# Will this change to a Trainium2 kernel pass its check?

The kernel runs 3 model parts in a row (bitnet, griffin, tinyllama) on the 8 cores of one Trainium2 chip. It is written with Tile and Bass and kept as a source tree under src/, which a build step joins into one file. The check builds it, runs it in the instruction-level simulator with the race detector on, and compares the outputs with a reference. The source before the change passes.

## The change

~~~diff
--- a/src/griffin/gates.py
+++ b/src/griffin/gates.py
@@ -23,32 +23,28 @@
         nc.scalar.activation(t["keep"], t["tr"], AF.Exp, scale=c, bias=c)
         nc.vector.scalar_tensor_tensor(t["minus"], t["keep"], -1.0, t["keep"], op0=OP.mult, op1=OP.mult)
         nc.vector.tensor_scalar(t["left"], t["minus"], 1.0, FLOOR, op0=OP.add, op1=OP.max)
-    def root(self):
-        self.k.nc.scalar.activation(self.t["root"], self.t["left"], AF.Sqrt)
-    def feed(self, psi, u):
+    def gate(self, psi, u):
         nc, t, i = self.k.nc, self.t, self.i
-        nc.vector.scalar_tensor_tensor(t["g1"], t["root"], 0.5, u, op0=OP.mult, op1=OP.mult)
         nc.scalar.activation(t["ti"], psi, AF.Tanh, scale=0.5, bias=self.half[:, 2 + i : 3 + i])
-        nc.vector.scalar_tensor_tensor(t["feed"], t["ti"], 1.0, t["g1"], op0=OP.add, op1=OP.mult)
+        nc.vector.scalar_tensor_tensor(t["g1"], t["ti"], 1.0, u, op0=OP.add, op1=OP.mult)
     def trail(self, out):
-        self.k.nc.vector.tensor_tensor_scan(out, self.t["keep"], self.t["feed"], 0.0, op0=OP.mult, op1=OP.add)
+        nc, t = self.k.nc, self.t
+        nc.scalar.activation(t["root"], t["left"], AF.Sqrt)
+        nc.vector.scalar_tensor_tensor(t["feed"], t["g1"], 0.5, t["root"], op0=OP.mult, op1=OP.mult)
+        nc.vector.tensor_tensor_scan(out, t["keep"], t["feed"], 0.0, op0=OP.mult, op1=OP.add)
 def recurrence(k, ex, gathered, chunks, wr, wi, u, side, prepared):
     (first, rest), mine = chunk_sources(chunks), k.tile("g_z_mine")
-    outputs = [Output(k.arena.bank("ri")[:, 0:T], w, c) for w in (wr, wi) for c in OWN_COLUMNS]
-    gates = [Gates(k, i, prepared) for i in range(2)]
-    for out in outputs[:2]:
+    outputs = [[Output(k.arena.bank("ri")[:, 0:T], w, c) for w in (wr, wi)] for c in OWN_COLUMNS]
+    for out in outputs[0]:
         out.add(k, first, False)
-    for n in range(2):
-        outputs[n].add(k, rest, True)
-        gates[n].keep(outputs[n].view)
-    for gate in gates:
-        gate.root()
-    load_table(k, 1, AF.Gelu_apprx_tanh)
-    for i in range(2):
-        outputs[2 + i].add(k, first + rest, True)
-        gates[i].feed(outputs[2 + i].view, u[i])
-        trail = k.tile(f"g_trail{i}")
-        gates[i].trail(trail[:])
+    for i, (keep, gate) in enumerate(outputs):
+        gates, trail = Gates(k, i, prepared), k.tile(f"g_trail{i}")
+        keep.add(k, first + rest if i else rest, True)
+        gates.keep(keep.view)
+        gate.add(k, first + rest if i else rest, True)
+        gates.gate(gate.view, u[i])
+        gates.trail(trail[:])
+        load_table(k, 1 + i, AF.Gelu_apprx_tanh if i else AF.Exp)
         k.nc.vector.tensor_tensor(mine[:, i, :], trail[:], side[i][:], op=OP.mult)
         ex.gather(gathered[i][:], mine[:, i, :])
 
--- a/src/griffin/plan.py
+++ b/src/griffin/plan.py
@@ -14,7 +14,7 @@
     *weight_plan("g_wd", 32, OWN, 2, 5, 10),
     ("g_rate", [P, 2], F32, 3, 7),
     ("g_half_b", [P, 4], F32, 3, 7),
-    *[(f"g_table{i}", [P, 1], F32, 6, 9) for i in range(2)],
+    *[(f"g_table{i}", [P, 1], F32, 6, 9) for i in range(3)],
     *[(f"g_sq{i}", [P, T], BF, 5, 6) for i in TWO],
     *[(f"g_x{i}", [P, 8, 1, T], BF, 5, 8) for i in TWO],
     ("g_row", [1, T], F32, 5, 6),
--- a/src/windows.py
+++ b/src/windows.py
@@ -1,13 +1,13 @@
 START, AFTER_MIX, IN_UP, IN_DOWN, IN_BRANCHES, IN_GATES, IN_OUT, IN_UP2, IN_PROJECT = range(9)
 WINDOWS = [
     ["b_wk", "b_wv", "b_wq", "b_wo"],
-    ["b_wg:4"],
-    ["b_wg:1", "b_wu", "b_wd"],
-    ["g_wu", "g_wy:1"],
-    ["g_wy:1", "g_wr"],
-    ["g_wi", "g_wo", "g_wg:2"],
-    ["g_wg:2"],
-    ["g_wup", "g_wd"],
+    ["b_wg"],
+    ["b_wu", "g_wu:1", "b_wd"],
+    ["g_wu:1", "g_wy:1"],
+    ["g_wy:1", "g_wr", "g_wi:1"],
+    ["g_wi:1", "g_wg:3", "g_wo"],
+    ["g_wg:1", "g_wup:1"],
+    ["g_wup:3", "g_wd"],
     ["t_wk", "t_wv", "t_wq", "t_kp_raw", "t_vp_raw", "t_wo", "b_ws"],
 ]
 LANDED = range(IN_UP, len(WINDOWS))
~~~

## Review

The diff rewrites the order of outputs, activations and table loads in src/griffin/gates.py. In that hunk, how do Gates, Output, load_table and chunk_sources connect, and which arena bank does every Output get?

~~~text
$ cat -n src/griffin/gates.py | sed -n '1,60p'
1	from src.common.base import AF, OP
2	from src.common.linear import Output
3	from src.griffin.config import OWN_COLUMNS, T, chunk_sources
4	FLOOR = 2.0**-100
5	def prepare(k):
6	    nc = k.nc
7	    rate, half = k.tile("g_rate"), k.tile("g_half_b")
8	    nc.scalar.activation(rate[:], k.vectors.both("griffin_rate"), AF.Softplus)
9	    nc.vector.tensor_scalar(rate[:], rate[:], -4.0, None, op0=OP.mult)
10	    for n, name in enumerate(("griffin_b_r", "griffin_b_i")):
11	        nc.vector.tensor_scalar(half[:, 2 * n : 2 * n + 2], k.vectors.both(name), 0.5, None, op0=OP.mult)
12	    return rate, half
13	def load_table(k, n, func):
14	    out = k.tile(f"g_table{n}")
15	    k.nc.scalar.activation(out[:], k.consts.ones32[:, 0:1], func)
16	class Gates:
17	    def __init__(self, k, i, prepared):
18	        self.k, self.i, (self.rate, self.half) = k, i, prepared
19	        self.t = {n: k.tile(f"g_{n}{i}")[:] for n in ("tr", "ti", "keep", "minus", "left", "root", "g1", "feed")}
20	    def keep(self, psr):
21	        nc, t, c, i = self.k.nc, self.t, self.rate[:, self.i : self.i + 1], self.i
22	        nc.scalar.activation(t["tr"], psr, AF.Tanh, scale=0.5, bias=self.half[:, i : i + 1])
23	        nc.scalar.activation(t["keep"], t["tr"], AF.Exp, scale=c, bias=c)
24	        nc.vector.scalar_tensor_tensor(t["minus"], t["keep"], -1.0, t["keep"], op0=OP.mult, op1=OP.mult)
25	        nc.vector.tensor_scalar(t["left"], t["minus"], 1.0, FLOOR, op0=OP.add, op1=OP.max)
26	    def root(self):
27	        self.k.nc.scalar.activation(self.t["root"], self.t["left"], AF.Sqrt)
28	    def feed(self, psi, u):
29	        nc, t, i = self.k.nc, self.t, self.i
30	        nc.vector.scalar_tensor_tensor(t["g1"], t["root"], 0.5, u, op0=OP.mult, op1=OP.mult)
31	        nc.scalar.activation(t["ti"], psi, AF.Tanh, scale=0.5, bias=self.half[:, 2 + i : 3 + i])
32	        nc.vector.scalar_tensor_tensor(t["feed"], t["ti"], 1.0, t["g1"], op0=OP.add, op1=OP.mult)
33	    def trail(self, out):
34	        self.k.nc.vector.tensor_tensor_scan(out, self.t["keep"], self.t["feed"], 0.0, op0=OP.mult, op1=OP.add)
35	def recurrence(k, ex, gathered, chunks, wr, wi, u, side, prepared):
36	    (first, rest), mine = chunk_sources(chunks), k.tile("g_z_mine")
37	    outputs = [Output(k.arena.bank("ri")[:, 0:T], w, c) for w in (wr, wi) for c in OWN_COLUMNS]
38	    gates = [Gates(k, i, prepared) for i in range(2)]
39	    for out in outputs[:2]:
40	        out.add(k, first, False)
41	    for n in range(2):
42	        outputs[n].add(k, rest, True)
43	        gates[n].keep(outputs[n].view)
44	    for gate in gates:
45	        gate.root()
46	    load_table(k, 1, AF.Gelu_apprx_tanh)
47	    for i in range(2):
48	        outputs[2 + i].add(k, first + rest, True)
49	        gates[i].feed(outputs[2 + i].view, u[i])
50	        trail = k.tile(f"g_trail{i}")
51	        gates[i].trail(trail[:])
52	        k.nc.vector.tensor_tensor(mine[:, i, :], trail[:], side[i][:], op=OP.mult)
53	        ex.gather(gathered[i][:], mine[:, i, :])
~~~

Lines 35-41 and 13-15 show four Outputs from arena.bank("ri") and load_table writing g_table{n}; the bank's placement is not shown. The diff also adds a third g_table entry and regroups WINDOWS. Where are banks, g_table, load_table, chunk_sources and the windows defined and used?

~~~text
$ grep -rnE 'bank\(|"ri"|g_table|load_table|chunk_sources|OWN_COLUMNS|WINDOWS|LANDED|IN_[A-Z]+|AFTER_MIX' src
src/griffin/gates.py:3:from src.griffin.config import OWN_COLUMNS, T, chunk_sources
src/griffin/gates.py:13:def load_table(k, n, func):
src/griffin/gates.py:14:    out = k.tile(f"g_table{n}")
src/griffin/gates.py:36:    (first, rest), mine = chunk_sources(chunks), k.tile("g_z_mine")
src/griffin/gates.py:37:    outputs = [Output(k.arena.bank("ri")[:, 0:T], w, c) for w in (wr, wi) for c in OWN_COLUMNS]
src/griffin/gates.py:46:    load_table(k, 1, AF.Gelu_apprx_tanh)
src/griffin/config.py:7:OWN_COLUMNS = [slice(i, OWN, 2) for i in range(2)]
src/griffin/config.py:9:def chunk_sources(chunks):
src/griffin/layer.py:8:from src.windows import IN_GATES, IN_OUT, IN_PROJECT, IN_UP2
src/griffin/layer.py:19:    w.window(IN_GATES, u[0][:, 0, 0, :])
src/griffin/layer.py:20:    gates.load_table(k, 0, AF.Exp)
src/griffin/layer.py:25:    w.window(IN_OUT, z[0][:, 0, 0, :])
src/griffin/layer.py:31:    w.window(IN_UP2, handover.chunks[0][:, 0, 0, :])
src/griffin/layer.py:37:    w.window(IN_PROJECT, hidden[2][:, 0, 0, :])
src/griffin/plan.py:17:    *[(f"g_table{i}", [P, 1], F32, 6, 9) for i in range(2)],
src/griffin/ffn.py:4:from src.griffin.config import HIDDEN_COLUMNS, OWN_COLUMNS, T, chunk_sources
src/griffin/ffn.py:14:    outputs = [Output(k.arena.bank("go")[:, 0:T], weights, OWN_COLUMNS[i]) for i in range(2)]
src/griffin/ffn.py:15:    waves(k, outputs, chunk_sources(chunks), 1, done)
src/griffin/ffn.py:28:    first, rest = chunk_sources(chunks)
src/griffin/ffn.py:29:    banks = [k.arena.bank("gu") for _ in range(6)]
src/griffin/ffn.py:55:    outputs = [Output(k.arena.bank("gd")[:, 0:T], weights, OWN_COLUMNS[i]) for i in range(2)]
src/griffin/ffn.py:56:    waves(k, outputs, chunk_sources(chunks), 3, finish)
src/griffin/branches.py:3:from src.griffin.config import OWN_COLUMNS, T, chunk_sources
src/griffin/branches.py:33:    nc, (first, rest) = k.nc, chunk_sources(chunks)
src/griffin/branches.py:34:    outputs = [Output(k.arena.bank("uy")[:, 0:T], w, OWN_COLUMNS[i]) for w in (wu, wy) for i in range(2)]
src/windows.py:1:START, AFTER_MIX, IN_UP, IN_DOWN, IN_BRANCHES, IN_GATES, IN_OUT, IN_UP2, IN_PROJECT = range(9)
src/windows.py:2:WINDOWS = [
src/windows.py:13:LANDED = range(IN_UP, len(WINDOWS))
src/schedule.py:22:from src.windows import LANDED, WINDOWS
src/schedule.py:23:PLAN = [*consts.PLAN, *warm.PLAN, *landed_plan(LANDED), *vectors.plan(VECTOR_ROWS), *BITNET, *GRIFFIN, *TINYLLAMA]
src/schedule.py:53:            k.stream = Stream(k, LOADS, WINDOWS)
src/banks.py:21:    "ri": (1, 2, 3, 4),
src/inputs.py:3:GRIFFIN_VECTORS = [f"griffin_{n}" for n in ("b_y", "b_u", "rate", "b_r", "b_i", "b_o", "g_m")]
src/inputs.py:4:GRIFFIN_WEIGHTS = [f"griffin_{n}" for n in ("w_y", "w_u", "w_r", "w_i", "w_o", "w_mgate", "w_mup", "w_mdown")]
src/inputs.py:8:    columns = [f"bitnet_{n}" for n in ("w_gate", "w_up")] + GRIFFIN_WEIGHTS
src/inputs.py:11:        **{n: (SHARD,) for n in (*GRIFFIN_VECTORS, "tinyllama_g_a")},
src/inputs.py:18:    sources += [([n], row_of(ins[n][:])) for n in (*GRIFFIN_VECTORS, "tinyllama_g_a")]
src/common/warm.py:9:    ps = k.arena.bank("warm")
src/common/arena.py:35:    def bank(self, name: str, dtype=F32):
src/common/arena.py:41:        return self.bank(name, BF)
(63 lines in all)
~~~

The grep put "ri" at src/banks.py:21 on banks 1-4, g_table at plan.py:17, and the windows in layer.py:19-37. Following layer.py from there: what is pre-opened before recurrence, in which order run windows, gathers and gates, and where do u, side and chunks come from?

~~~text
$ cat -n src/griffin/layer.py | sed -n '1,50p'
1	from src.common.base import AF
2	from src.common.exchange import exchange
3	from src.common.handover import HandOver
4	from src.common.norms import Rstd
5	from src.common.warm import keep_warm
6	from src.griffin import branches, ffn, gates
7	from src.griffin.config import D
8	from src.windows import IN_GATES, IN_OUT, IN_PROJECT, IN_UP2
9	def run(k, y0, handover, rates, conv, last_output, send_next):
10	    w, x = k.stream, [y0[:, i, :] for i in range(2)]
11	    u, z = ([k.tile(f"g_{n}{i}") for i in range(2)] for n in "uz")
12	    keep_warm(k, 2.5)
13	    for tiles, engine in ((range(10), "dve"), (range(10, 16), "act")):
14	        branches.gain_weights(k, w["g_wu"], tiles, engine)
15	    branches.gain_weights(k, w["g_wy"], range(8), "act")
16	    with exchange(k, u) as ex:
17	        rstd = Rstd(k, "g_n1", handover.rows, D)
18	        own_u, side = branches.branches(k, ex, u, handover.chunks, rstd, w["g_wu"], w["g_wy"], conv)
19	    w.window(IN_GATES, u[0][:, 0, 0, :])
20	    gates.load_table(k, 0, AF.Exp)
21	    with exchange(k, [*z, last_output.tails]) as ex:
22	        last_output.send(ex)
23	        last_output.turn(0)
24	        gates.recurrence(k, ex, z, u, w["g_wr"], w["g_wi"], own_u, side, rates)
25	    w.window(IN_OUT, z[0][:, 0, 0, :])
26	    last_output.turn(1)
27	    keep_warm(k, 2.0)
28	    handover = HandOver(k, ("g_sq1_", "g_x1g", "g_row1", "g_rows1"), 2)
29	    with exchange(k, handover.outs) as ex:
30	        x1 = ffn.output_projection(k, ex, handover, z, w["g_wo"], x)
31	    w.window(IN_UP2, handover.chunks[0][:, 0, 0, :])
32	    hidden = [k.tile(f"g_hid{i}") for i in range(4)]
33	    keep_warm(k, 3.0)
34	    with exchange(k, hidden) as ex:
35	        started = ffn.start_up(k, handover.chunks, Rstd(k, "g_n2", handover.rows, D), w["g_wg"], w["g_wup"])
36	        ffn.finish_up(k, ex, hidden, handover.chunks, started, w["g_wup"])
37	    w.window(IN_PROJECT, hidden[2][:, 0, 0, :])
38	    gathered = k.tile("t_x")
39	    keep_warm(k, 3.0)
40	    with exchange(k, [gathered]) as ex:
41	        y = ffn.down(k, hidden, w["g_wd"], x1)
42	        send_next(ex, gathered, y)
43	    return y, gathered
~~~

The diff changes the g_table count in plan.py, which output takes which bank, and the windows in which some weight parts are loaded. In plan.py, which numbers stand behind g_wu, g_wi, g_wg, g_wup and the Gates tiles?

~~~text
$ cat -n src/griffin/plan.py | sed -n '1,60p'
1	from src.common.base import BF, F32, P
2	from src.common.norms import rstd_plan
3	from src.common.stream import weight_plan
4	from src.griffin.config import OWN, OWN_HIDDEN, T
5	TWO, FOUR = range(2), range(4)
6	PLAN = [
7	    *weight_plan("g_wu", 16, OWN, 2, 2, 6),
8	    *weight_plan("g_wy", 16, OWN, 2, 2, 6),
9	    *weight_plan("g_wr", 16, OWN, 2, 3, 7),
10	    *weight_plan("g_wi", 16, OWN, 2, 3, 7),
11	    *weight_plan("g_wo", 16, OWN, 2, 3, 8),
12	    *weight_plan("g_wg", 16, OWN_HIDDEN, 4, 4, 9),
13	    *weight_plan("g_wup", 16, OWN_HIDDEN, 4, 5, 9),
14	    *weight_plan("g_wd", 32, OWN, 2, 5, 10),
15	    ("g_rate", [P, 2], F32, 3, 7),
16	    ("g_half_b", [P, 4], F32, 3, 7),
17	    *[(f"g_table{i}", [P, 1], F32, 6, 9) for i in range(2)],
18	    *[(f"g_sq{i}", [P, T], BF, 5, 6) for i in TWO],
19	    *[(f"g_x{i}", [P, 8, 1, T], BF, 5, 8) for i in TWO],
20	    ("g_row", [1, T], F32, 5, 6),
21	    ("g_rows", [8, T], F32, 5, 6),
22	    *rstd_plan("g_n1", T, 6, 6),
23	    *[(f"g_side_in{i}", [P, T], F32, 6, 6) for i in TWO],
24	    *[(f"g_side{i}", [P, T], F32, 6, 7) for i in TWO],
25	    ("g_bias", [P, 2], F32, 3, 6),
26	    *[(f"g_wide{i}", [P, T + 3], F32, 3, 6) for i in TWO],
27	    *[(f"g_conv{i}_{j}", [P, T], F32, 6, 7) for i in TWO for j in FOUR],
28	    ("g_u_mine", [P, 2, T], BF, 6, 7),
29	    *[(f"g_u{i}", [P, 8, 1, T], BF, 6, 7) for i in TWO],
30	    *[(f"g_{n}{i}", [P, T], F32, 7, 7) for i in TWO for n in ("tr", "ti", "keep", "minus", "left", "root", "g1", "feed", "trail")],
31	    ("g_z_mine", [P, 2, T], BF, 6, 8),
32	    *[(f"g_z{i}", [P, 8, 1, T], BF, 6, 8) for i in TWO],
33	    *[(f"g_x1_{i}", [P, T], F32, 8, 10) for i in TWO],
34	    *[(f"g_x1_mine{i}", [P, T], BF, 8, 9) for i in TWO],
35	    *[(f"g_sq1_{i}", [P, T], BF, 8, 8) for i in TWO],
36	    *[(f"g_x1g{i}", [P, 8, 1, T], BF, 8, 9) for i in TWO],
37	    ("g_row1", [1, T], F32, 8, 9),
38	    ("g_rows1", [8, T], F32, 8, 9),
39	    *rstd_plan("g_n2", T, 9, 9),
40	    *[(f"g_h_{n}{i}", [P, T], F32, 9, 9) for n in "abc" for i in FOUR],
41	    *[(f"g_hid_mine{i}", [P, T], BF, 9, 10) for i in FOUR],
42	    *[(f"g_hid{i}", [P, 8, 1, T], BF, 9, 10) for i in FOUR],
43	    ("g_y", [P, 2, T], BF, 10, 12),
44	    ("g_y_mine", [P, 2, OWN], BF, 11, 12),
45	    ("g_y_all", [P, 8, 2, OWN], BF, 11, 13),
46	]
~~~

The grep showed schedule.py:53 building Stream from LOADS and WINDOWS, which the diff regroups. Where are the stream class, weight_plan and the window method defined, and who uses them?

~~~text
$ grep -rnE 'class |Stream|weight_plan|landed|def window|LOADS|\.window\(' src
src/griffin/gates.py:16:class Gates:
src/griffin/layer.py:19:    w.window(IN_GATES, u[0][:, 0, 0, :])
src/griffin/layer.py:25:    w.window(IN_OUT, z[0][:, 0, 0, :])
src/griffin/layer.py:31:    w.window(IN_UP2, handover.chunks[0][:, 0, 0, :])
src/griffin/layer.py:37:    w.window(IN_PROJECT, hidden[2][:, 0, 0, :])
src/griffin/plan.py:3:from src.common.stream import weight_plan
src/griffin/plan.py:7:    *weight_plan("g_wu", 16, OWN, 2, 2, 6),
src/griffin/plan.py:8:    *weight_plan("g_wy", 16, OWN, 2, 2, 6),
src/griffin/plan.py:9:    *weight_plan("g_wr", 16, OWN, 2, 3, 7),
src/griffin/plan.py:10:    *weight_plan("g_wi", 16, OWN, 2, 3, 7),
src/griffin/plan.py:11:    *weight_plan("g_wo", 16, OWN, 2, 3, 8),
src/griffin/plan.py:12:    *weight_plan("g_wg", 16, OWN_HIDDEN, 4, 4, 9),
src/griffin/plan.py:13:    *weight_plan("g_wup", 16, OWN_HIDDEN, 4, 5, 9),
src/griffin/plan.py:14:    *weight_plan("g_wd", 32, OWN, 2, 5, 10),
src/griffin/weights.py:2:LOADS = [
src/schedule.py:10:from src.common.stream import Stream, landed_plan
src/schedule.py:23:PLAN = [*consts.PLAN, *warm.PLAN, *landed_plan(LANDED), *vectors.plan(VECTOR_ROWS), *BITNET, *GRIFFIN, *TINYLLAMA]
src/schedule.py:24:LOADS = [*bitnet_weights.LOADS, *griffin_weights.LOADS, *tinyllama_weights.LOADS]
src/schedule.py:53:            k.stream = Stream(k, LOADS, WINDOWS)
src/common/handover.py:4:class HandOver:
src/common/section.py:1:class Section:
src/common/arena.py:4:class Entry:
src/common/arena.py:25:class Arena:
src/common/gated.py:2:class Job:
src/common/stream.py:4:def weight_plan(name, tiles, columns, parts, born, dies):
src/common/stream.py:6:def landed_plan(windows):
src/common/stream.py:7:    return [(f"landed{n}", [1, 8], BF, 0, 99) for n in windows]
src/common/stream.py:11:class Weight:
src/common/stream.py:16:class Stream:
src/common/stream.py:38:    def window(self, n, after=None, sent=None):
src/common/stream.py:45:            tile = self.k.tile(f"landed{n}")
src/common/consts.py:13:class Consts:
src/common/vectors.py:9:class Vectors:
src/common/linear.py:2:class Output:
src/common/exchange.py:13:class Exchange:
src/common/norms.py:28:class Rstd:
src/common/kernel.py:2:class Rank:
src/common/kernel.py:15:class Kernel:
src/tinyllama/plan.py:2:from src.common.stream import weight_plan
src/tinyllama/plan.py:5:    *weight_plan("t_wq", 16, 512, 2, 9, 11),
(59 lines in all)
~~~

plan.py:7-14 shows the parts and lifetimes of the weights, layer.py:19-37 the IN_GATES, IN_OUT, IN_UP2 and IN_PROJECT windows, and the grep placed Stream at src/common/stream.py:16. How does window split a name with ":n", and which semaphore does its DMA count?

~~~text
$ cat -n src/common/stream.py | sed -n '1,70p'
1	from src.common.base import BF, P
2	from src.common.exchange import reads_gathered
3	RING = 24
4	def weight_plan(name, tiles, columns, parts, born, dies):
5	    return [(f"{name}_{i}", [P, n, columns], BF, born, dies) for i, (_, n) in enumerate(cut(tiles, parts))]
6	def landed_plan(windows):
7	    return [(f"landed{n}", [1, 8], BF, 0, 99) for n in windows]
8	def cut(tiles, parts):
9	    step = -(-tiles // parts)
10	    return [(first, min(step, tiles - first)) for first in range(0, tiles, step)]
11	class Weight:
12	    def __init__(self, tiles, step):
13	        self.tiles, self.step = tiles, step
14	    def __call__(self, tile, columns=slice(None)):
15	        return self.tiles[tile // self.step][:, tile % self.step, columns]
16	class Stream:
17	    def __init__(self, k, loads, windows):
18	        self.k, self.done, self.count = k, {}, 0
19	        self.sems = [k.tc.alloc_semaphore(f"stream{i}") for i in range(RING)]
20	        self.loads, self.windows = dict(loads), windows
21	        assert set(self.loads) == {n.partition(":")[0] for w in windows for n in w}
22	    def issue(self, tile, pairs, reads=(), queue=None):
23	        k, sem = self.k, self.sems[self.count % RING]
24	        self.count += 1
25	        with k.tc.tile_critical(name=f"load{self.count}", done={(sem, 16 * len(pairs)): [t[:] for t in (tile, *reads)]}):
26	            for out, in_ in pairs:
27	                (queue or k.nc.sync).dma_start(out=out, in_=in_).then_inc(sem, 16)
28	    def load(self, item):
29	        name, _, count = item.partition(":")
30	        makers = self.loads[name](self.k)
31	        weight = self.done.setdefault(name, Weight([], 0))
32	        first = len(weight.tiles)
33	        for i in range(first, first + int(count) if count else len(makers)):
34	            tile = self.k.tile(f"{name}_{i}")
35	            self.issue(tile, makers[i](tile))
36	            weight.tiles.append(tile)
37	            weight.step = weight.tiles[0].shape[1]
38	    def window(self, n, after=None, sent=None):
39	        if sent is not None:
40	            tile = self.k.arena.made[sent]
41	            at = (slice(0, 1), *[0] * (len(tile.shape) - 2), slice(0, 8))
42	            source = self.k.zeros if tile.dtype == BF else self.k.consts.ones32
43	            self.k.nc.sync.dma_start(out=tile[at], in_=source[0:1, 0:8])
44	        if after is not None:
45	            tile = self.k.tile(f"landed{n}")
46	            reads_gathered(self.k, self.k.nc.sync.dma_start(out=tile[:], in_=after[0:1, 0:8]))
47	        for item in self.windows[n]:
48	            self.load(item)
49	    def __getitem__(self, name: str):
50	        return self.done[name]
51	def by_rows(pieces, parts, pattern="(k p) c -> p k c", **sizes):
52	    views = [(at, v.rearrange(pattern, **(sizes or dict(p=P))), v.shape[1]) for at, v in pieces]
53	    def part(first, n):
54	        return lambda tile: [(tile[:, :, at : at + width], v[:, first : first + n, :]) for at, v, width in views]
55	    return [part(first, n) for first, n in cut(views[0][1].shape[1], parts)]
56	def sliced(weight, parts):
57	    return lambda k: by_rows([(0, k.ins[weight][:, :])], parts)
58	def grouped(weight, group, parts, run=None):
59	    def load_short(k):
60	        view = k.ins[weight].rearrange("(r p i) c -> i p r c", p=P, i=group)
61	        def part(first, n):
62	            at = [(i, slice(c, c + run)) for i in range(group) for c in range(0, view.shape[3], run)]
63	            return lambda tile: [(tile[:, i::group, c], view[i, :, first : first + n, c]) for i, c in at]
64	        return [part(first, n) for first, n in cut(view.shape[2], parts)]
65	    def load(k):
66	        view = k.ins[weight].rearrange("(r p i) c -> p r (i c)", p=P, i=group)
67	        ranks = view.shape[1]
68	        def part(first, n):
69	            return lambda tile: [(tile[:].rearrange("p (r i) c -> p r (i c)", i=group), view[:, first : first + n])]
70	        return [part(first, n) for first, n in cut(ranks, parts)]
~~~

The grep put arena.bank in src/common/arena.py:35 and the "ri" banks at banks.py:21; memory placement of the third g_table and of weights goes through the same file. How does the arena place tiles and banks, and can two live tiles share bytes?

~~~text
$ cat -n src/common/arena.py | sed -n '1,60p'
1	from src.common.base import BF, F32, P, size_of
2	LIMIT = 207 * 1024
3	BANK_BYTES = 2048
4	class Entry:
5	    def __init__(self, name, shape, dtype, born, dies):
6	        self.name, self.shape, self.dtype, self.born, self.dies = name, list(shape), dtype, born, dies
7	        size = size_of(dtype)
8	        for n in shape[1:]:
9	            size *= n
10	        self.size = -(-size // 32) * 32
11	        self.offset = None
12	def place(entries: list[Entry], limit: int = LIMIT) -> int:
13	    top, done = 0, []
14	    for e in sorted(entries, key=lambda e: (-e.size, e.born, e.name)):
15	        spot = 0
16	        for other in sorted((o for o in done if o.born <= e.dies and e.born <= o.dies), key=lambda o: o.offset):
17	            if other.offset - spot >= e.size:
18	                break
19	            spot = max(spot, other.offset + other.size)
20	        e.offset = spot
21	        done.append(e)
22	        top = max(top, spot + e.size)
23	    assert top <= limit, f"SBUF plan needs {top} bytes a partition, {limit} are there"
24	    return top
25	class Arena:
26	    def __init__(self, sbuf, psum, entries: list[tuple], banks: dict[str, tuple]):
27	        self.sbuf, self.psum, self.banks, self.uses, self.made = sbuf, psum, banks, {}, {}
28	        self.entries = {e[0]: Entry(*e) for e in entries}
29	        assert len(self.entries) == len(entries), "two entries of one name"
30	        self.top = place(list(self.entries.values()))
31	    def tile(self, name: str):
32	        e = self.entries.pop(name)
33	        self.made[name] = tile = self.sbuf.tile(e.shape, e.dtype, name=name, tag=name, offset=e.offset)
34	        return tile
35	    def bank(self, name: str, dtype=F32):
36	        n = self.uses[name] = self.uses.get(name, -1) + 1
37	        bank = self.banks[name][n % len(self.banks[name])]
38	        shape = [P, BANK_BYTES // size_of(dtype)]
39	        return self.psum.tile(shape, dtype, name=f"{name}_{n}", tag=f"{name}_{bank}", offset=bank * BANK_BYTES)
40	    def half(self, name: str):
41	        return self.bank(name, BF)
42	def usage(entries) -> list[int]:
43	    return [sum(e.size for e in entries if e.born <= s <= e.dies) for s in range(14)]
~~~

gates.py:37 and branches.py:34 both construct Outputs from arena banks, and own_u and side reach recurrence from branches.branches (layer.py:18). Which tiles, banks, weights and activation functions does that file use before the gates?

~~~text
$ cat -n src/griffin/branches.py | sed -n '1,75p'
1	from src.common.base import AF, OP, P
2	from src.common.linear import Output
3	from src.griffin.config import OWN_COLUMNS, T, chunk_sources
4	def prepare(k):
5	    v, bias, total = k.nc.vector, k.vectors.both("griffin_b_u"), k.tile("g_bias")
6	    wide = [k.tile(f"g_wide{i}") for i in range(2)]
7	    v.tensor_tensor(total[:], k.vectors.both("griffin_taps0"), k.vectors.both("griffin_taps1"), op=OP.add)
8	    for j in (2, 3):
9	        v.tensor_tensor(total[:], total[:], k.vectors.both(f"griffin_taps{j}"), op=OP.add)
10	    v.tensor_tensor(total[:], total[:], bias, op=OP.mult)
11	    for i in range(2):
12	        v.tensor_scalar(wide[i][:, 0:3], k.vectors("griffin_b_u", i).to_broadcast([P, 3]), -1.0, None, op0=OP.mult)
13	    return total, wide
14	def gain_weights(k, weights, tiles, engine):
15	    for tile in tiles:
16	        view, gain = weights(tile), k.vectors(f"griffin_g_a{tile // 2}", tile % 2)
17	        if engine == "act":
18	            k.nc.scalar.activation(view, view, AF.Copy, scale=gain)
19	        else:
20	            k.nc.vector.tensor_scalar(view, view, gain, None, op0=OP.mult)
21	def convolve(k, i, wide, total, mine):
22	    v, acc = k.nc.vector, [k.tile(f"g_conv{i}_{j}") for j in range(4)]
23	    tap = lambda j: k.vectors(f"griffin_taps{j}", i)
24	    v.tensor_scalar(acc[0][:], wide[:, 0:T], tap(0), total[:, i : i + 1], op0=OP.mult, op1=OP.add)
25	    for j in (1, 2):
26	        v.scalar_tensor_tensor(acc[j][:], wide[:, j : j + T], tap(j), acc[j - 1][:], op0=OP.mult, op1=OP.add)
27	    def last(out):
28	        v.scalar_tensor_tensor(out, wide[:, 3 : 3 + T], tap(3), acc[2][:], op0=OP.mult, op1=OP.add)
29	        return out
30	    last(mine)
31	    return lambda: last(acc[3][:])
32	def branches(k, ex, gathered, chunks, rstd, wu, wy, prepared):
33	    nc, (first, rest) = k.nc, chunk_sources(chunks)
34	    outputs = [Output(k.arena.bank("uy")[:, 0:T], w, OWN_COLUMNS[i]) for w in (wu, wy) for i in range(2)]
35	    total, wide = prepared
36	    for out in outputs[:2]:
37	        out.add(k, first, False)
38	    outputs[0].add(k, rest, True)
39	    rstd.totals()
40	    outputs[1].add(k, rest, True)
41	    r, own, side, mine = rstd.spread(), [], [], k.tile("g_u_mine")
42	    for i in range(2):
43	        nc.vector.tensor_tensor(wide[i][:, 3 : 3 + T], outputs[i].view, r[:], op=OP.mult)
44	        own.append(convolve(k, i, wide[i], total, mine[:, i, :]))
45	        ex.gather(gathered[i][:], mine[:, i, :])
46	    own = [make() for make in own]
47	    gain_weights(k, wy, range(8, 16), "act")
48	    for i in range(2):
49	        outputs[2 + i].add(k, first + rest, True)
50	        a = k.tile(f"g_side_in{i}")
51	        nc.vector.tensor_tensor(a[:], outputs[2 + i].view, r[:], op=OP.mult)
52	        side.append(k.tile(f"g_side{i}"))
53	        nc.scalar.activation(side[i][:], a[:], AF.Gelu_apprx_tanh, bias=k.vectors("griffin_b_y", i))
54	    return own, side
~~~

stream.py:22-48 rotates 24 semaphores over the loads; arena.py:12-24 places by plan phase; branches.py:47 scales the second g_wy part in place on ScalarE. Following the moved window names: where are windows called, and what are the weights' parts, phases and loads?

~~~text
$ grep -rnE 'window\(|w(eight_plan|indow)|\.issue\(|sent=|": \([0-9]|^ +\("?[a-z]_w|_w[a-z]+"|RING|_w[a-z]+.: ' src
src/griffin/layer.py:8:from src.windows import IN_GATES, IN_OUT, IN_PROJECT, IN_UP2
src/griffin/layer.py:14:        branches.gain_weights(k, w["g_wu"], tiles, engine)
src/griffin/layer.py:15:    branches.gain_weights(k, w["g_wy"], range(8), "act")
src/griffin/layer.py:18:        own_u, side = branches.branches(k, ex, u, handover.chunks, rstd, w["g_wu"], w["g_wy"], conv)
src/griffin/layer.py:19:    w.window(IN_GATES, u[0][:, 0, 0, :])
src/griffin/layer.py:24:        gates.recurrence(k, ex, z, u, w["g_wr"], w["g_wi"], own_u, side, rates)
src/griffin/layer.py:25:    w.window(IN_OUT, z[0][:, 0, 0, :])
src/griffin/layer.py:30:        x1 = ffn.output_projection(k, ex, handover, z, w["g_wo"], x)
src/griffin/layer.py:31:    w.window(IN_UP2, handover.chunks[0][:, 0, 0, :])
src/griffin/layer.py:35:        started = ffn.start_up(k, handover.chunks, Rstd(k, "g_n2", handover.rows, D), w["g_wg"], w["g_wup"])
src/griffin/layer.py:36:        ffn.finish_up(k, ex, hidden, handover.chunks, started, w["g_wup"])
src/griffin/layer.py:37:    w.window(IN_PROJECT, hidden[2][:, 0, 0, :])
src/griffin/layer.py:41:        y = ffn.down(k, hidden, w["g_wd"], x1)
src/griffin/plan.py:3:from src.common.stream import weight_plan
src/griffin/plan.py:7:    *weight_plan("g_wu", 16, OWN, 2, 2, 6),
src/griffin/plan.py:8:    *weight_plan("g_wy", 16, OWN, 2, 2, 6),
src/griffin/plan.py:9:    *weight_plan("g_wr", 16, OWN, 2, 3, 7),
src/griffin/plan.py:10:    *weight_plan("g_wi", 16, OWN, 2, 3, 7),
src/griffin/plan.py:11:    *weight_plan("g_wo", 16, OWN, 2, 3, 8),
src/griffin/plan.py:12:    *weight_plan("g_wg", 16, OWN_HIDDEN, 4, 4, 9),
src/griffin/plan.py:13:    *weight_plan("g_wup", 16, OWN_HIDDEN, 4, 5, 9),
src/griffin/plan.py:14:    *weight_plan("g_wd", 32, OWN, 2, 5, 10),
src/griffin/weights.py:3:    ("g_wu", grouped("griffin_w_u", 2, 2)),
src/griffin/weights.py:4:    ("g_wy", grouped("griffin_w_y", 2, 2)),
src/griffin/weights.py:5:    ("g_wr", grouped("griffin_w_r", 2, 2)),
src/griffin/weights.py:6:    ("g_wi", grouped("griffin_w_i", 2, 2)),
src/griffin/weights.py:7:    ("g_wo", grouped("griffin_w_o", 2, 2)),
src/griffin/weights.py:8:    ("g_wg", grouped("griffin_w_mgate", 2, 4)),
src/griffin/weights.py:9:    ("g_wup", grouped("griffin_w_mup", 2, 4)),
src/griffin/weights.py:10:    ("g_wd", grouped("griffin_w_mdown", 4, 2, 256)),
src/windows.py:3:    ["b_wk", "b_wv", "b_wq", "b_wo"],
src/windows.py:5:    ["b_wg:1", "b_wu", "b_wd"],
src/windows.py:6:    ["g_wu", "g_wy:1"],
src/windows.py:7:    ["g_wy:1", "g_wr"],
src/windows.py:8:    ["g_wi", "g_wo", "g_wg:2"],
src/windows.py:10:    ["g_wup", "g_wd"],
src/windows.py:11:    ["t_wk", "t_wv", "t_wq", "t_kp_raw", "t_vp_raw", "t_wo", "b_ws"],
src/schedule.py:22:from src.windows import LANDED, WINDOWS
src/schedule.py:41:        shared.project(k.stream["b_ws"])
src/banks.py:2:    "turn": (0, 1, 2, 3, 4, 5, 6),
(135 lines in all)
~~~

The lines shown leave out src/bitnet, but griffin parts are shown: two for g_wu, g_wi, g_wy and g_wo, four for g_wg and g_wup. For the windows AFTER_MIX, IN_UP, IN_DOWN and IN_BRANCHES: where does the code before griffin open them, what does it load and when does it use b_wg?

~~~text
$ grep -rnE 'window\(|window =|\.issue|weight_plan\(|"b_w|k\.stream|with exchange|issue\(' src/bitnet
src/bitnet/layer.py:17:    k.stream.window(START)
src/bitnet/layer.py:34:    w, vT = k.stream, k.tile("b_vT")
src/bitnet/layer.py:35:    rope = qkv.Rope(k, 0, "b_kT0", qkv.project_all(k, "kv", hT, w["b_wk"]))
src/bitnet/layer.py:36:    k.nc.scalar.copy(vT[:], qkv.project_all(k, "kv", hT, w["b_wv"]))
src/bitnet/layer.py:42:    w, last, chunks = k.stream, [k.tile(f"b_{n}4T") for n in "kv"], [k.tile(f"b_mix{i}") for i in range(3)]
src/bitnet/layer.py:43:    with exchange(k, [*last, *chunks], 4) as ex:
src/bitnet/layer.py:47:        rope0 = qkv.query(k, 0, hT, w["b_wq"])
src/bitnet/layer.py:52:        rope1 = qkv.query(k, 1, hT, w["b_wq"])
src/bitnet/layer.py:56:        rope2 = qkv.query(k, 2, half, w["b_wq"])
src/bitnet/layer.py:69:    w = k.stream
src/bitnet/layer.py:70:    rest = ffn.rest_weights(k, w["b_wg"], w["b_wu"])
src/bitnet/layer.py:75:    with exchange(k, hidden) as ex:
src/bitnet/layer.py:77:        ffn.up(k, ex, hidden, handover.chunks, rstd, w["b_wg"], w["b_wu"], rest)
src/bitnet/layer.py:78:    w.window(IN_DOWN, hidden[1][:, 0, :])
src/bitnet/layer.py:82:    with exchange(k, handover.outs) as ex:
src/bitnet/layer.py:86:        y, tail = ffn.down(k, hidden, w["b_wd"], x1, done)
src/bitnet/layer.py:89:    w.window(IN_BRANCHES, handover.chunks[0][:, 0, 0, :])
src/bitnet/layer.py:97:    k.stream.window(AFTER_MIX, sent="b_mix_mine1")
src/bitnet/layer.py:101:    with exchange(k, handover.outs) as ex:
src/bitnet/layer.py:102:        x1 = wo.output_projection(k, ex, handover, chunks, k.stream["b_wo"], xT)
src/bitnet/layer.py:103:    k.stream.window(IN_UP, handover.chunks[0][:, 0, :])
src/bitnet/plan.py:8:    *[(f"b_wg_{i}", [P, 4, OWN_HIDDEN], BF, 0, 4) for i in range(5)],
src/bitnet/plan.py:9:    *[(f"b_wu_{i}", [P, 4, OWN_HIDDEN], BF, 0, 4) for i in range(5)],
src/bitnet/plan.py:10:    *[(f"b_wr_{i}", [P, 4, REST_ROWS], BF, 3, 4) for i in range(5)],
src/bitnet/plan.py:11:    *[(f"b_wd_{i}", [P, 8, 256], BF, 1, 5) for i in THREE],
src/bitnet/plan.py:12:    ("b_wd_3", [P, 4, 256], BF, 1, 5),
src/bitnet/plan.py:13:    *[(f"b_ws_{i}", [P, 8, P], BF, 10, 13) for i in THREE],
src/bitnet/plan.py:14:    ("b_ws_3", [P, 4, P], BF, 10, 13),
src/bitnet/plan.py:33:    *[(f"b_w{n}_0", [P, TILES, P], BF, 0, 1) for n in "kv"],
src/bitnet/plan.py:34:    ("b_w4", [P, TILES, 2 * KV_SHARE], BF, 0, 2),
src/bitnet/plan.py:35:    *weight_plan("b_wq", TILES, OWN, 4, 0, 2),
src/bitnet/plan.py:36:    *weight_plan("b_wo", TILES, OWN, 4, 0, 3),
src/bitnet/weights.py:10:    tile, columns = k.tile("b_w4"), Rank(k.nc.gpsimd).own(KV_SHARE, 4 * P)
src/bitnet/weights.py:48:    ("b_wk", pair_head("bitnet_w_k")),
src/bitnet/weights.py:49:    ("b_wv", pair_head("bitnet_w_v")),
src/bitnet/weights.py:50:    ("b_wq", model_columns("bitnet_w_q", 4, pattern="(p k) c -> p k c", k=TILES)),
src/bitnet/weights.py:51:    ("b_wo", model_columns("bitnet_w_o", 4)),
src/bitnet/weights.py:52:    ("b_wg", model_rows("bitnet_w_gate", 4)),
src/bitnet/weights.py:53:    ("b_wu", model_rows("bitnet_w_up", 4)),
src/bitnet/weights.py:54:    ("b_wd", hidden_rows("bitnet_w_down", 0)),
(44 lines in all)
~~~

bitnet/layer.py:97, 103, 78 and 89 open AFTER_MIX, IN_UP, IN_DOWN and IN_BRANCHES; plan.py:8-12 gives b_wg and b_wu five tiles and b_wd four. The diff puts g_wu_0 ahead of b_wd, so stream.py:23 moves b_wd on the ring. Which calls of issue take further ring places, and who reads the first loads?

~~~text
$ grep -rnE 'issue\(|\.sems|"b_w4"|b_w4|arena\.top|"b_w[kv]"|b_wd|"b_wo"|LOADS = ' src
src/griffin/weights.py:2:LOADS = [
src/windows.py:3:    ["b_wk", "b_wv", "b_wq", "b_wo"],
src/windows.py:5:    ["b_wg:1", "b_wu", "b_wd"],
src/schedule.py:24:LOADS = [*bitnet_weights.LOADS, *griffin_weights.LOADS, *tinyllama_weights.LOADS]
src/common/section.py:4:        self.sems = {e: k.section_semaphore(e) for e in engines}
src/common/section.py:13:        inst.then_inc(self.sems[engine], 1)
src/common/section.py:18:            on.wait_ge(self.sems[engine], value)
src/common/section.py:20:        for mark in marks or [(engine, None) for engine in self.sems]:
src/common/section.py:29:                self.done[self.sems[engine], value] = [t[:] for t in tiles]
src/common/stream.py:19:        self.sems = [k.tc.alloc_semaphore(f"stream{i}") for i in range(RING)]
src/common/stream.py:22:    def issue(self, tile, pairs, reads=(), queue=None):
src/common/stream.py:23:        k, sem = self.k, self.sems[self.count % RING]
src/common/stream.py:35:            self.issue(tile, makers[i](tile))
src/common/vectors.py:19:        k.stream.issue(self.rows, pairs, queue=k.nc.scalar)
src/common/vectors.py:23:        k.stream.issue(self.short, [(self.short[:, 0 : 2 * P], views[0]), (self.short[:, 2 * P :], views[1])])
src/common/exchange.py:18:        return self.cc.sems[self.used - 1]
src/tinyllama/angles.py:6:    k.stream.issue(row, [(row[:, i, at : at + 32], k.ins[name][:, :]) for i, name in enumerate(names) for at in (0, 32)], queue=k.nc.scalar)
src/tinyllama/weights.py:10:LOADS = [
src/tinyllama/attend.py:72:    k.stream.issue(v_row, [(v_row[:].rearrange("o b e -> o (b e)"), v[:])], [v], queue=k.nc.scalar)
src/bitnet/layer.py:35:    rope = qkv.Rope(k, 0, "b_kT0", qkv.project_all(k, "kv", hT, w["b_wk"]))
src/bitnet/layer.py:36:    k.nc.scalar.copy(vT[:], qkv.project_all(k, "kv", hT, w["b_wv"]))
src/bitnet/layer.py:86:        y, tail = ffn.down(k, hidden, w["b_wd"], x1, done)
src/bitnet/layer.py:102:        x1 = wo.output_projection(k, ex, handover, chunks, k.stream["b_wo"], xT)
src/bitnet/plan.py:11:    *[(f"b_wd_{i}", [P, 8, 256], BF, 1, 5) for i in THREE],
src/bitnet/plan.py:12:    ("b_wd_3", [P, 4, 256], BF, 1, 5),
src/bitnet/plan.py:34:    ("b_w4", [P, TILES, 2 * KV_SHARE], BF, 0, 2),
src/bitnet/plan.py:36:    *weight_plan("b_wo", TILES, OWN, 4, 0, 3),
src/bitnet/weights.py:10:    tile, columns = k.tile("b_w4"), Rank(k.nc.gpsimd).own(KV_SHARE, 4 * P)
src/bitnet/weights.py:47:LOADS = [
src/bitnet/weights.py:48:    ("b_wk", pair_head("bitnet_w_k")),
src/bitnet/weights.py:49:    ("b_wv", pair_head("bitnet_w_v")),
src/bitnet/weights.py:51:    ("b_wo", model_columns("bitnet_w_o", 4)),
src/bitnet/weights.py:54:    ("b_wd", hidden_rows("bitnet_w_down", 0)),
src/bitnet/embed.py:18:    k.stream.issue(own, [(own[:, 0:2, :], two), (own[0:64, 2, :], x[256:320, columns])])
src/bitnet/embed.py:21:    k.stream.issue(shared, pairs)
~~~

Six issue calls outside Stream.load take ring places: embed.py:18 and 21, vectors.py:19 and 23, angles.py:6 and attend.py:72, three of these on the scalar queue; the grep shows b_wk and b_wv read at bitnet/layer.py:35-36, but not who reads the vectors and angles loads. From schedule.py:53, which builds the stream: in what order do vectors, the angles and the layers run?

~~~text
$ cat -n src/schedule.py | sed -n '1,80p'
1	from src.banks import BANKS
2	from src.bitnet import layer as bitnet
3	from src.bitnet import result as out0
4	from src.bitnet import weights as bitnet_weights
5	from src.bitnet.plan import PLAN as BITNET
6	from src.common import consts, vectors, warm
7	from src.common.arena import Arena
8	from src.common.kernel import Kernel
9	from src.common.outputs import store_on_first
10	from src.common.stream import Stream, landed_plan
11	from src.common.warm import keep_warm
12	from src.griffin import branches, gates
13	from src.griffin import layer as griffin
14	from src.griffin import result as out1
15	from src.griffin import weights as griffin_weights
16	from src.griffin.plan import PLAN as GRIFFIN
17	from src.inputs import VECTOR_ROWS, load_vectors
18	from src.tinyllama import angles, cache, qkv
19	from src.tinyllama import layer as tinyllama
20	from src.tinyllama import weights as tinyllama_weights
21	from src.tinyllama.plan import PLAN as TINYLLAMA
22	from src.windows import LANDED, WINDOWS
23	PLAN = [*consts.PLAN, *warm.PLAN, *landed_plan(LANDED), *vectors.plan(VECTOR_ROWS), *BITNET, *GRIFFIN, *TINYLLAMA]
24	LOADS = [*bitnet_weights.LOADS, *griffin_weights.LOADS, *tinyllama_weights.LOADS]
25	def layers(k):
26	    made = {}
27	    def after_input():
28	        k.vectors = load_vectors(k)
29	        made["angles"] = angles.load(k)
30	    def before_up():
31	        made["rates"], made["conv"] = gates.prepare(k), branches.prepare(k)
32	        made["angles"] = angles.spread(k, made["angles"])
33	    y0, tail, handover, shared = bitnet.run(k, after_input, before_up)
34	    output0, all1, all_shared = out0.Output(k, tail, handover.chunks), k.tile("g_y_all"), k.tile("b_y_shared")
35	    blocks = cache.query_blocks(k)
36	    send_x3 = lambda ex, gathered, y: qkv.send(k, ex, gathered, y)
37	    y1, x3 = griffin.run(k, y0, handover, made["rates"], made["conv"], output0, send_x3)
38	    turned = out1.turn_output(k, y1)
39	    def other_outputs(ex):
40	        out1.send(k, ex, all1, turned)
41	        shared.project(k.stream["b_ws"])
42	        k.nc.gpsimd.tensor_copy(all_shared[:, 0], shared.mine[:])
43	        ex.to_first(all_shared[:], [(lambda r: all_shared[:, r], shared.mine[:])])
44	        store_on_first(k, [*output0.stores(), *out1.stores(k, all1)])
45	        keep_warm(k, 5.0)
46	    def last_stores():
47	        store_on_first(k, shared.stores(all_shared), "act")
48	    tinyllama.run(k, y1, x3, blocks, made["angles"], [all1, all_shared], other_outputs, last_stores)
49	def run(tc, ins, outs):
50	    with tc.sbuf_pool(name="sbuf", bufs=1) as sbuf, tc.psum_pool(name="psum", bufs=1) as psum:
51	        k = Kernel(tc, ins, outs, Arena(sbuf, psum, PLAN, BANKS))
52	        with tc.manual_schedule():
53	            k.stream = Stream(k, LOADS, WINDOWS)
54	            layers(k)
~~~

schedule.py:27-32 loads vectors and angles in after_input, and prepares gates in before_up, ahead of griffin.run at line 37; where embed issues its loads was not shown. Phases, bank order and gate arithmetic are closed on read lines; the first ring readers and the SBUF top stay open. Does the changed kernel pass?

## Verdict

1. The change pairs the gate outputs per column, moves the half and root factors, adds g_table2 and loads g_wu_0, g_wi_0, b_wg_4, g_wg_2 and g_wup_0 one window earlier.
2. Memory: plan.py gives births b_wg 0, g_wu 2, g_wi 3, g_wg 4, g_wup 5; arena.py:16 separates tiles whose phases meet. The diff leaves the births of the weights as they are, and each moved part is likely still loaded on bytes that are free by then.
3. Parts: The loads of g_wu and g_wy are all issued before griffin's layer.py:14, that of g_wy_1 by IN_BRANCHES at bitnet/layer.py:89. The last load of g_wi is issued at griffin's layer.py:19, that of g_wg at line 25 and that of g_wup at line 31.
4. Ring: stream.py:23 repeats after 24 issues. Putting g_wu_0 ahead of b_wd and g_wg_0 to g_wg_2 ahead of g_wo shifts ring places by few; the loads 24 issues before are likely waited for before the gathered read at stream.py:46. Not all of their readers were shown, so this stays open.
5. Banks: four Outputs take banks 1-4 once each before any matmul, so only the pairing differs.
6. Arithmetic: (ti+1)*u*0.5*root equals the former product; the tiles are F32, and root follows left, g1 follows ti. Engine order per column has no backward wait.
7. g_table2 adds 32 bytes; the SBUF top was not read, so this stays open but light. The ring weighs most and likely holds: passes.

Forecast: passes.

## The check

~~~text
tile_stack_bitnet_griffin_tinyllama.py: 51 modules, 1855 lines
Relative error of output 0 in the simulator: 5.014e-03
Relative error of output 1 in the simulator: 6.483e-03
Relative error of output 2 in the simulator: 6.536e-03
1 passed
~~~

## What the pass rests on

The check passed, and the relative errors are 5.014e-03, 6.483e-03 and 6.536e-03. gates.py takes four "ri" Outputs before the first matmul, and banks.py:21 gives four banks. What does Tile state about a tile that is allocated over another still in use?

~~~text
$ grep -rnE 'overlap|waiting for tile slot|releas(e|ed|es) .*(tile|slot)|same tag|uninitialized' docs
(library or docs, not printed)
~~~

banks.py:21 was shown by the grep for the "ri" entry, and branches.py:34 names "uy". Which banks do "uy", "turn", "go" and the other names hold?

~~~text
$ cat -n src/banks.py | sed -n '1,45p'
1	BANKS = {
2	    "turn": (0, 1, 2, 3, 4, 5, 6),
3	    "kv": (7, 0, 1),
4	    "vt": (2, 3),
5	    "spread": (4,),
6	    "angle": (5, 6),
7	    "q": (3, 0, 7),
8	    "s": (4, 5, 6, 4, 5, 6, 0, 1),
9	    "pT": (2, 3, 4),
10	    "mix": (1, 7, 5),
11	    "own": (4, 5),
12	    "vec": (5,),
13	    "wo": (7, 0, 6),
14	    "down": (3, 4, 5),
15	    "sq": (1, 2),
16	    "tot": (1,),
17	    "rest": (2,),
18	    "gu": (3, 4, 5, 6, 7, 0),
19	    "y": (2, 3, 4),
20	    "uy": (5, 6, 7, 0),
21	    "ri": (1, 2, 3, 4),
22	    "go": (5, 6),
23	    "gd": (7, 0),
24	    "kT": (2, 3, 4),
25	    "tx": (5,),
26	    "tq": (6,),
27	    "tk": (7,),
28	    "tv": (0,),
29	    "trs": (1,),
30	    "qT": (5,),
31	    "ts": (2, 3, 4, 6),
32	    "tp": (7, 0),
33	    "tm": (1,),
34	    "two": (5,),
35	    "shared": (6,),
36	    "y2": (2,),
37	    "tangle": (2,),
38	    "warm": (3, 0, 0, 0, 2, 3),
39	}
~~~

banks.py shows "ri" on banks 1, 2, 3 and 4. The search in docs pointed to docs/trainium-docs/programming-models/02-tile.md:48, on tiles placed by offset whose bytes overlap. What does it state for a tile of an overlapping offset written while the earlier one is still to be read?

~~~text
$ cat -n docs/trainium-docs/programming-models/02-tile.md | sed -n '44,66p'
(library or docs, not printed)
~~~

02-tile.md:48 states that the first write of a tile placed by offset waits for the last use of the tile written earlier on its bytes. banks.py:21 gives every "ri" Output its own bank. What does the check report if the two Outputs of column 0 share bank 1?

In gates.py the changed recurrence opens the keep and gate accumulations of column 0 on the first chunk, before keep gets the rest. That is safe because "ri" in banks.py:21 gives them banks 1 and 2. With both on bank 1, the first matmul of gate waits for the last use of keep, which is the Tanh after keep's rest matmuls. Those stand behind the gate matmul in program order on the same engine under tc.manual_schedule (schedule.py:52). Neither can go on, so Tile's scheduler should find a deadlock at the build.

~~~diff
--- a/src/banks.py
+++ b/src/banks.py
@@ -18,7 +18,7 @@
     "gu": (3, 4, 5, 6, 7, 0),
     "y": (2, 3, 4),
     "uy": (5, 6, 7, 0),
-    "ri": (1, 2, 3, 4),
+    "ri": (1, 1, 3, 4),
     "go": (5, 6),
     "gd": (7, 0),
     "kT": (2, 3, 4),
~~~

Likely a deadlock at the build: Tile's scheduler should report a wait for a tile slot or release on the second "ri" tile, before any core runs; no race and no wrong values should be reported.

~~~text
tile_stack_bitnet_griffin_tinyllama.py: 51 modules, 1855 lines
E   concourse.bass_interp.DeadlockException: Deadlock detected!
E   Tile ri_1_2160 (needed by I-2171, InstMatmult from src/common/linear.py:10) is waiting for a slot of tag 'ri_1' (without tag= or offset=, a tile's tag is its name) of pool 'psum' (bufs=1); all of that tag's slots are held by ri_0_2159.
E   If the tiles on a line above must be live at the same time, raise bufs= for their tag or give some of them another tag.
E   If tiles on the same bytes must be live at the same time, give one of them other bytes, for example with offset= or a larger ring window.
Core 0 deadlocked waiting for tile slot ri_1_2160 (space=PSUM, bytes=262144, tag=Some("ri_1_psum_98")) in I-2171
(cores stuck: [0]; every core's waits and its program are in check.log)
1 failed
~~~

## Why

The changed kernel passed. In src/griffin/gates.py, recurrence opens the keep and gate accumulations of column 0 on the first chunk, before keep receives the rest and its Tanh reads it. "ri" in src/banks.py puts those two on banks 1 and 2. With banks (1, 1, 3, 4), Tile's scheduler stopped the build: tile ri_1_2160, needed by a matmul from src/common/linear.py:10, waited for the slot held by ri_0_2159, while keep's remaining matmuls are written behind the gate's first ones. That run bears out the separate banks alone; no run isolates the earlier weight windows, the stream semaphores' ring places or the room for g_table2. Across these runs, the first two "ri" Outputs, both opened on the first chunk before either received the rest, built on separate banks, and the build deadlocked when they shared one.

Read before the verdict: src/griffin/gates.py:1-60, src/griffin/layer.py:1-50, src/griffin/plan.py:1-60, src/common/stream.py:1-70, src/common/arena.py:1-60, src/griffin/branches.py:1-75, src/schedule.py:1-80.
